# Will this change to a Trainium2 kernel pass its check?

The kernel runs 3 model parts in a row (internlm, longf, tinymoe) on the 8 cores of one Trainium2 chip. It is written with Tile and Bass and kept as a source tree under src/, which a build step joins into one file. The check builds it, runs it in the instruction-level simulator with the race detector on, and compares the outputs with a reference. The source before the change passes.

## The change

~~~diff
--- a/src/common/warm.py
+++ b/src/common/warm.py
@@ -1,3 +1,8 @@
+def start_pe(k, count, bank):
+    k.nc.tensor.wait_ge(k.s.con, 1)
+    rows = k.t.ones.unsqueeze(1).to_broadcast([128, 4, 128])
+    for _ in range(count):
+        k.nc.tensor.matmul(k.bank[bank], k.t.ones, rows, start=True, stop=True)
 def pe(k, count, bank):
     rows = k.t.ident.unsqueeze(1).to_broadcast([128, 4, 128])
     for _ in range(count):
--- a/src/longf/config.py
+++ b/src/longf/config.py
@@ -10,8 +10,9 @@
 SCALE = 0.125
 LOCAL_TILE = ({1: 0, 2: 1}, {4: 0, 3: 1})
 LOCAL_TOKEN = (0, 64, 128, 192, 128, 192, 0, 64)
-LOAD_QKV, LOAD_BO, LOAD_VEC, LOAD_BUP, LOAD_BDOWN = (BEFORE + n for n in (2, 3, 11, 12, 13))
-LOADS = 14
-BIASES = 5
+LOAD_QKV, LOAD_BO, LOAD_VEC, LOAD_BUP, LOAD_BDOWN = (BEFORE + n for n in (2, 6, 14, 15, 16))
+LOAD_BIASES = range(BEFORE + 3, BEFORE + 6)
+LOADS = 17
+B_V, B_Q, B_K = 0, 192, 384
 BIG_O, BIG_UP, BIG_DOWN = 4, 8, 10
 
--- a/src/longf/plan.py
+++ b/src/longf/plan.py
@@ -3,7 +3,7 @@
 from src.common.routes import EIGHT, SIXTEEN
 from src.common.types import BF, F32
 from src.internlm.config import LOADS as BEFORE
-from src.longf.config import BIG_DOWN, BIG_O, BIG_UP, HALF, HEADS, LOAD_QKV
+from src.longf.config import B_K, B_Q, B_V, BIG_DOWN, BIG_O, BIG_UP, HALF, HEADS, LOAD_BO
 PLACES = {
     "q": (R2, (128, 2, 256), BF), "kk": (R2 + 1024, (128, 2, 384), BF), "vv": (R2 + 2560, (128, 3, 192), BF),
     "lx": (R2 + 3712, (128, 2, 2, 3, 128), BF), "lown": (R2 + 8320, (128, 2, 3, 64), BF), "lmix": (R2 + 9088, (64, 3, 256), BF),
@@ -11,27 +11,19 @@
     "x1b": (R2 + 14464, (128, 384), BF), "x1T": (R2 + 15232, (128, 3, 2, 64), BF), "xg": (R2 + 16000, (128, 4, 3, 2, 64), BF), "hid": (R2 + 19072, (128, 6, 256), BF),
     "part2": (R2 + 22144, (128, 2, 768), BF), "got2": (R2 + 28288, (128, 4, 384), BF), "sum2": (R2 + 31360, (128, 2, 384), F32),
     "y1b": (R2 + 34432, (128, 384), BF), "rows": (R2 + 35200, (128, 1536), BF), "vec": (R2 + 38272, (128, 4, 384), BF),
-    "bqk": (R2 + 41344, (128, 4), BF), "bqf": (R2 + 41376, (128, 4), F32), "bn": (R2 + 41408, (128, 6), F32), "mv": (R2 + 41440, (128, 2), F32),
+    "bn": (R2 + 41408, (128, 6), F32), "mv": (R2 + 41440, (128, 2), F32),
     "ln": (R2 + 41472, (128, 8), F32),
     "wq2": (C, (128, 6, 192), BF), "wk2": (C + 2304, (128, 6, 192), BF), "wv2": (C + 4608, (128, 6, 192), BF), "wo2": (C + 6912, (128, 6, 768), BF),
     "wu": (C + 16128, (128, 6, 768), BF), "wd": (C + 25344, (128, 6, 768), BF), "y1": (R2 + 22144, (128, 8, 384), BF),
 }
-LOCAL = "bl bb lk lq ld la lo st pr rs ct xb xf xt xv up ge dn dc dd zz yb".split()
+LOCAL = "lk lq ld la lo st pr rs ct xb xf xt xv up ge dn dc dd zz yb".split()
 REMOTE = ["x2r0", "x2r1", "x2o", "x2h", "x3r", "x4r", "x4b", "y1c", "y1r"]
 SENT = ["x2s", "x2hs", "x3s", "x4s", "x4bs", "y1cs", "y1s"]
 def load_heads(k):
     by_chunk = lambda n: k.ins["longf_" + n].rearrange("(h p c) n -> p h c n", h=2, c=3)
     loads = [(dst.rearrange("p (h c) n -> p h c n", h=2), by_chunk(n)) for dst, n in ((k.t.wq2, "w_q"), (k.t.wk2, "w_k"), (k.t.wv2, "w_v"))]
+    loads += [(k.t.rows[64:65, at : at + 192], k.ins["longf_" + n][:].unsqueeze(0)) for at, n in ((B_V, "b_v"), (B_Q, "b_q"), (B_K, "b_k"))]
     stream.small(k.nc, k.ring, BEFORE, loads)
-def load_biases(k):
-    t, get = k.t, lambda n: k.ins["longf_" + n]
-    loads = [
-        (t.bqk[:, 0:1], get("b_q")[0:128].unsqueeze(1)), (t.bqk[:, 1:2], get("b_k")[0:128].unsqueeze(1)),
-        (t.bqk[0:64, 2:3], get("b_q")[128:192].unsqueeze(1)), (t.bqk[64:128, 2:3], get("b_k")[128:192].unsqueeze(1)),
-        (t.rows[64:65, 0:192], get("b_v")[:].unsqueeze(0)),
-    ]
-    for dst, src in loads:
-        k.nc.scalar.dma_start(dst, src).then_inc(k.s.bl, 16)
 def load_small(k):
     t, ins = k.t, k.ins
     row = lambda n, lo, hi: ins["longf_" + n][lo:hi].unsqueeze(0)
@@ -39,7 +31,7 @@
     for j, n in enumerate(("g_a", "b_a", "g_m", "b_m")):
         loads += [(t.vec[64 * h : 64 * h + 64, j], row(n, HALF * h, HALF * h + HALF).to_broadcast([64, HALF])) for h in range(2)]
     loads += [(t.rows[0:1, 0:768], row("b_up", 0, 768)), (t.rows[32:33, 0:768], row("b_down", 0, 768))]
-    stream.small(k.nc, k.ring, LOAD_QKV + 1, loads)
+    stream.small(k.nc, k.ring, LOAD_BO, loads)
 def load_big(k, j, dst, name, credits):
     src = k.ins["longf_" + name].rearrange("(c p) n -> p c n", p=128)
     stream.large(k.nc, k.big, j, [([(dst[:, c : c + 2], src[:, c : c + 2]) for c in (0, 2, 4)], credits)])
--- a/src/longf/project.py
+++ b/src/longf/project.py
@@ -2,47 +2,40 @@
 from src.common.routes import SIXTEEN
 from src.common.stream import RING
 from src.common.types import ACT, ALU
-from src.longf.config import BIASES, CHUNKS, LOAD_QKV, OWNERS, SCALE
+from src.longf.config import B_K, B_Q, B_V, CHUNKS, LOAD_BIASES, LOAD_QKV, OWNERS, SCALE
 ORDER = (1, 0)
 KBANK, QBANK = (2, 5), (3, 6)
-def bias_dve(k):
-    dve, t = k.nc.vector, k.t
-    dve.wait_ge(k.s.bl, 16 * BIASES)
-    dve.tensor_copy(t.bqf[:, 1:3], t.bqk[:, 1:3])
-    dve.tensor_scalar(t.bqf[:, 0:1], t.bqk[:, 0:1], SCALE, None, ALU.mult).then_inc(k.s.bb, 1)
 def pe(k, n):
     pe, t, s, l = k.nc.tensor, k.t, k.s, ORDER[n]
     if n == 0:
-        for j in range(LOAD_QKV - 2, LOAD_QKV + 1):
+        for j in (*range(LOAD_QKV - 2, LOAD_QKV + 1), *LOAD_BIASES):
             pe.wait_ge(k.ring[j % RING], 16 * (j // RING + 1))
-        pe.wait_ge(s.bl, 16 * BIASES)
         pe.wait_ge(s.ex, 10)
+    ones, row = t.ones[64:65, :], lambda at, lo, hi: t.rows[64:65, at + lo : at + hi]
+    kacc, qacc = k.bank[KBANK[n]], k.bank[QBANK[n]]
+    biases = [(kacc[:, 0:128], row(B_K, 0, 128), ones), (kacc[0:64, 128:256], row(B_Q, 128, 192), ones), (kacc[64:128, 128:256], row(B_K, 128, 192), ones),
+              (qacc[:, 0:128], row(B_Q, 0, 128), ones), (qacc[:, 128:320], ones, row(B_V, 0, 192))]
+    for out, left, right in biases:
+        pe.matmul(out, left, right, start=True, stop=False, skip_group_check=True)
     pe.wait_ge(getattr(s, f"x2r{l}"), SIXTEEN * OWNERS)
     x = [t.lx[:, l, c // 3, c % 3] for c in range(CHUNKS)]
-    acc = k.bank[KBANK[n]]
-    accumulate(pe, acc[:, 0:128], ((t.wk2[:, c, 0:128], x[c]) for c in range(CHUNKS)))
+    accumulate(pe, kacc[:, 0:128], ((t.wk2[:, c, 0:128], x[c]) for c in range(CHUNKS)), new=False)
     for c in range(CHUNKS):
-        pe.matmul(acc[0:64, 128:256], t.wq2[:, c, 128:192], x[c], start=c == 0, stop=c == CHUNKS - 1, skip_group_check=True)
-        last = pe.matmul(acc[64:128, 128:256], t.wk2[:, c, 128:192], x[c], start=c == 0, stop=c == CHUNKS - 1, skip_group_check=True)
+        pe.matmul(kacc[0:64, 128:256], t.wq2[:, c, 128:192], x[c], start=False, stop=c == CHUNKS - 1, skip_group_check=True)
+        last = pe.matmul(kacc[64:128, 128:256], t.wk2[:, c, 128:192], x[c], start=False, stop=c == CHUNKS - 1, skip_group_check=True)
     last.then_inc(s.lk, 1)
-    acc = k.bank[QBANK[n]]
-    accumulate(pe, acc[:, 0:128], ((t.wq2[:, c, 0:128], x[c]) for c in range(CHUNKS)))
-    bias = (t.ones[64:65, :], t.rows[64:65, 0:192])
-    accumulate(pe, acc[:, 128:320], [bias, *((x[c], t.wv2[:, c]) for c in range(CHUNKS))]).then_inc(s.lq, 1)
+    accumulate(pe, qacc[:, 0:128], ((t.wq2[:, c, 0:128], x[c]) for c in range(CHUNKS)), new=False)
+    accumulate(pe, qacc[:, 128:320], ((x[c], t.wv2[:, c]) for c in range(CHUNKS)), new=False).then_inc(s.lq, 1)
 def dve(k, n):
     dve, t, l, acc = k.nc.vector, k.t, ORDER[n], k.bank[KBANK[n]]
     here = slice(128 * l, 128 * l + 128)
-    if n == 0:
-        dve.wait_ge(k.s.bb, 1)
     dve.wait_ge(k.s.lk, n + 1)
-    dve.tensor_scalar(t.kk[:, 0, here], acc[:, 0:128], t.bqf[:, 1:2], None, ALU.add)
-    dve.tensor_scalar(t.q[0:64, 1, here], acc[0:64, 128:256], t.bqf[0:64, 2:3], SCALE, ALU.add, ALU.mult)
-    dve.tensor_scalar(t.kk[0:64, 1, here], acc[64:128, 128:256], t.bqf[64:128, 2:3], None, ALU.add).then_inc(k.s.ld, 1)
+    dve.tensor_copy(t.kk[:, 0, here], acc[:, 0:128])
+    dve.tensor_copy(t.kk[0:64, 1, here], acc[64:128, 128:256])
+    dve.tensor_scalar(t.q[0:64, 1, here], acc[0:64, 128:256], SCALE, None, ALU.mult).then_inc(k.s.ld, 1)
 def act(k, n):
     a, t, l, acc = k.nc.scalar, k.t, ORDER[n], k.bank[QBANK[n]]
-    if n == 0:
-        a.wait_ge(k.s.bb, 1)
     a.wait_ge(k.s.lq, n + 1)
-    a.activation(t.q[:, 0, 128 * l : 128 * l + 128], acc[:, 0:128], ACT.Identity, bias=t.bqf[:, 0:1], scale=SCALE)
+    a.activation(t.q[:, 0, 128 * l : 128 * l + 128], acc[:, 0:128], ACT.Copy, scale=SCALE)
     a.copy(t.vv[:, l], acc[:, 128:320]).then_inc(k.s.la, 1)
 
--- a/src/order/attention.py
+++ b/src/order/attention.py
@@ -13,6 +13,7 @@
     mplan.load_pieces(k, 0, 1)
     k.here = k.nc.sync.partition_id() == 0
 def pe(k):
+    warm.start_pe(k, 8, 6)
     for i in range(2):
         turn.pe(k, i)
         project.pe(k, i, 0, 16, ("wk", "wv"))
@@ -59,7 +60,6 @@
     for b in range(3):
         output.block_pe(k, 0, b)
 def act(k):
-    lplan.load_biases(k)
     k.nc.scalar.preload_act_table_set("natural_log_exp_and_others")
     norm.act(k, 0)
     norm.act(k, 1)
--- a/src/order/longf.py
+++ b/src/order/longf.py
@@ -30,7 +30,6 @@
     for step, u in zip("xxtxttxxtxtt", (10, 11, 10, 12, 11, 12, 13, 14, 13, 15, 14, 15)):
         (attend.exp_act if step == "x" else attend.turned_act)(k, u)
 def dve(k):
-    project.bias_dve(k)
     for n in range(2):
         project.dve(k, n)
     steps = {"m": attend.max_dve, "w": attend.weigh_dve, "o": attend.mixed_dve}
~~~

## Review

No result has been printed yet; the change loads the three biases by the stream ring, in three loads instead of five, drops the semaphores bl and bb, and adds early matmuls from t.ones. How does src/common/stream.py split loads over the ring, and which engine issues them?

~~~text
$ cat -n src/common/stream.py | sed -n '1,17p'
1	RING, BIG, PARTS = 16, 4, 3
2	def semaphores(tc):
3	    return [tc.alloc_semaphore(f"ring{n}") for n in range(RING)], [tc.alloc_semaphore(f"big{n}") for n in range(BIG)]
4	def small(nc, ring, first, loads):
5	    for j, (dst, src) in enumerate(loads, first):
6	        if j >= RING:
7	            nc.sync.wait_ge(ring[j % RING], 16 * (j // RING))
8	        nc.sync.dma_start(dst, src).then_inc(ring[j % RING], 16)
9	def large(nc, big, first, loads):
10	    for j, (parts, credits) in enumerate(loads, first):
11	        assert len(parts) == PARTS
12	        if j >= BIG:
13	            nc.sync.wait_ge(big[j % BIG], 16 * PARTS * (j // BIG))
14	        for sem, value in credits:
15	            nc.sync.wait_ge(sem, value)
16	        for dst, src in parts:
17	            nc.sync.dma_start(dst, src).then_inc(big[j % BIG], 16)
~~~

small() in stream.py issues on nc.sync and waits for load j minus 16 before reusing a ring semaphore. Open hazards: semaphore counts after renumbering, PSUM banks 2, 3, 5, 6, start=True flags, t.ones. Which order do the engines' programs in src/order/attention.py have?

~~~text
$ cat -n src/order/attention.py | sed -n '1,80p'
1	from src.common import consts, warm
2	from src.internlm import attend, gather, heads, norm, output, plan, project, turn
3	from src.longf import handover
4	from src.longf import plan as lplan
5	from src.tinymoe import plan as mplan
6	def sp(k):
7	    plan.load(k)
8	    lplan.load_heads(k)
9	    plan.load_output(k)
10	    lplan.load_output(k)
11	    lplan.load_small(k)
12	    mplan.load_small(k)
13	    mplan.load_pieces(k, 0, 1)
14	    k.here = k.nc.sync.partition_id() == 0
15	def pe(k):
16	    for i in range(2):
17	        turn.pe(k, i)
18	        project.pe(k, i, 0, 16, ("wk", "wv"))
19	    project.pe(k, 0, 0, 16, ("wq",))
20	    turn.pe(k, 2)
21	    project.pe(k, 1, 0, 16, ("wq",))
22	    for i in range(2, 5):
23	        u = 2 * (i - 2)
24	        project.pe(k, i, 0, 3)
25	        if u:
26	            attend.mix_pe(k, u - 1)
27	        heads.pe(k, i - 2)
28	        project.pe(k, i, 3, 8)
29	        attend.scores_pe(k, u)
30	        attend.scores_pe(k, u + 1)
31	        if i < 4:
32	            turn.pe(k, i + 1)
33	        project.pe(k, i, 8, 12)
34	        if i == 4:
35	            heads.pe(k, 3)
36	        attend.turn_pe(k, u)
37	        project.pe(k, i, 12, 16)
38	        attend.mix_pe(k, u)
39	        attend.turn_pe(k, u + 1)
40	    attend.scores_pe(k, 6)
41	    attend.scores_pe(k, 7)
42	    attend.mix_pe(k, 5)
43	    heads.pe(k, 4)
44	    attend.turn_pe(k, 6)
45	    attend.scores_pe(k, 8)
46	    attend.scores_pe(k, 9)
47	    attend.mix_pe(k, 6)
48	    attend.turn_pe(k, 7)
49	    warm.pe(k, 2, 6)
50	    attend.mix_pe(k, 7)
51	    warm.pe(k, 2, 6)
52	    attend.turn_pe(k, 8)
53	    attend.turn_pe(k, 9)
54	    warm.pe(k, 2, 6)
55	    attend.mix_pe(k, 8)
56	    warm.pe(k, 2, 6)
57	    attend.mix_pe(k, 9)
58	    output.begin_pe(k, 0)
59	    for b in range(3):
60	        output.block_pe(k, 0, b)
61	def act(k):
62	    lplan.load_biases(k)
63	    k.nc.scalar.preload_act_table_set("natural_log_exp_and_others")
64	    norm.act(k, 0)
65	    norm.act(k, 1)
66	    norm.act(k, 2)
67	    project.value_act(k, 0)
68	    norm.act(k, 3)
69	    for i in range(2, 5):
70	        u = 2 * (i - 2)
71	        heads.act(k, i - 2)
72	        project.value_act(k, i - 1)
73	        if i == 2:
74	            norm.act(k, 4)
75	        attend.exp_act(k, u)
76	        attend.exp_act(k, u + 1)
77	        if i == 4:
78	            heads.act(k, 3)
79	        attend.turned_act(k, u)
80	        attend.turned_act(k, u + 1)
~~~

The memory of the constants decides what start_pe reads. Where does src/common/consts.py write t.ones, and which increments of s.con follow which writes?

~~~text
$ cat -n src/common/consts.py | sed -n '1,41p'
1	import ml_dtypes
2	import numpy as np
3	from src.common.arena import CONST
4	from src.common.routes import IDS, rank
5	from src.common.types import ALU, BF, F32
6	NEG = -float(2**100)
7	PLACES = {
8	    "ident": (CONST, (128, 128), BF), "ones": (CONST + 256, (128, 128), BF), "causal": (CONST + 512, (128, 128), BF),
9	    "near": (CONST + 768, (128, 128), BF), "far": (CONST + 1024, (128, 128), BF), "zero": (CONST + 1280, (128, 128), BF),
10	    "pair": (CONST + 1536, (128, 128), F32), "pick": (CONST + 2048, (128, 64), BF), "place": (CONST + 2176, (128, 192), BF),
11	    "eps6": (CONST + 2560, (128, 1), F32), "eps5": (CONST + 2592, (128, 1), F32), "quarter": (CONST + 2624, (128, 128), BF),
12	    "rep": (CONST + 2880, (128, 128), BF),
13	}
14	EPS, CAUSAL, PAIR, RANKED, REP = 4, 7, 11, 17, 19
15	def act(k):
16	    k.nc.scalar.dma_start(k.t.ident, k.nc.inline_tensor(np.eye(128, dtype=ml_dtypes.bfloat16), name="identity")[:]).then_inc(k.s.idl, 16)
17	def pool(k):
18	    g, t, con = k.nc.gpsimd, k.t, k.s.con
19	    g.memset(t.ones, 1.0).then_inc(con, 1)
20	    g.memset(t.zero, 0.0).then_inc(con, 1)
21	    g.memset(t.eps6, 1e-6).then_inc(con, 1)
22	    g.memset(t.eps5, 1e-5).then_inc(con, 1)
23	    g.memset(t.pair, 0.0).then_inc(con, 1)
24	    g.memset(t.quarter, 0.25).then_inc(con, 1)
25	    g.wait_ge(con, 6)
26	    g.affine_select(t.causal, t.zero, [[-1, 128]], ALU.is_ge, NEG, base=0, channel_multiplier=1).then_inc(con, 1)
27	    g.affine_select(t.pick, t.ones[:, 0:64], [[-2, 64]], ALU.is_equal, 0.0, base=-1, channel_multiplier=1).then_inc(con, 1)
28	    for n, off in enumerate((0, 64, -64)):
29	        g.wait_ge(con, 8 + n)
30	        g.affine_select(t.pair, t.pair, [[-1, 128]], ALU.not_equal, 0.5, base=off, channel_multiplier=1).then_inc(con, 1)
31	    for arm in g.switch_core_id(n=IDS):
32	        me, way = rank(arm), 1 if rank(arm) < 4 else -1
33	        for mask, sign in ((t.near, way), (t.far, -way)):
34	            g.affine_select(mask, t.zero, [[-sign, 128]], ALU.is_ge, NEG, base=0, channel_multiplier=sign).then_inc(con, 1)
35	        for h in range(2):
36	            g.affine_select(t.place[:, 96 * h : 96 * h + 96], t.ones[:, 0:96], [[-2, 96]], ALU.is_equal, 0.0, base=64 * me - 1 - 64 * h, channel_multiplier=1).then_inc(con, 1)
37	    g.wait_ge(con, RANKED - 2)
38	    for lo, base, sign in ((0, 63, -1), (96, -64, 1)):
39	        g.affine_select(t.place[:, lo : lo + 96], t.place[:, lo : lo + 96], [[0, 96]], ALU.is_ge, 0.0, base=base, channel_multiplier=sign).then_inc(con, 1)
40	    for h in range(2):
41	        g.affine_select(t.rep[:, 64 * h : 64 * h + 64], t.ones[:, 0:64], [[-1, 64]], ALU.is_equal, 0.0, base=0, channel_multiplier=1).then_inc(con, 1)
~~~

Pool sets t.ones first, and each of its writes in consts.py lines 19 to 41 raises con by 1. The file src/longf/project.py holds the changed matmuls. Which lines did the old source have around accumulate, banks and waits?

~~~text
$ cat -n src/longf/project.py | sed -n '1,47p'
1	from src.common.matmul import accumulate
2	from src.common.routes import SIXTEEN
3	from src.common.stream import RING
4	from src.common.types import ACT, ALU
5	from src.longf.config import BIASES, CHUNKS, LOAD_QKV, OWNERS, SCALE
6	ORDER = (1, 0)
7	KBANK, QBANK = (2, 5), (3, 6)
8	def bias_dve(k):
9	    dve, t = k.nc.vector, k.t
10	    dve.wait_ge(k.s.bl, 16 * BIASES)
11	    dve.tensor_copy(t.bqf[:, 1:3], t.bqk[:, 1:3])
12	    dve.tensor_scalar(t.bqf[:, 0:1], t.bqk[:, 0:1], SCALE, None, ALU.mult).then_inc(k.s.bb, 1)
13	def pe(k, n):
14	    pe, t, s, l = k.nc.tensor, k.t, k.s, ORDER[n]
15	    if n == 0:
16	        for j in range(LOAD_QKV - 2, LOAD_QKV + 1):
17	            pe.wait_ge(k.ring[j % RING], 16 * (j // RING + 1))
18	        pe.wait_ge(s.bl, 16 * BIASES)
19	        pe.wait_ge(s.ex, 10)
20	    pe.wait_ge(getattr(s, f"x2r{l}"), SIXTEEN * OWNERS)
21	    x = [t.lx[:, l, c // 3, c % 3] for c in range(CHUNKS)]
22	    acc = k.bank[KBANK[n]]
23	    accumulate(pe, acc[:, 0:128], ((t.wk2[:, c, 0:128], x[c]) for c in range(CHUNKS)))
24	    for c in range(CHUNKS):
25	        pe.matmul(acc[0:64, 128:256], t.wq2[:, c, 128:192], x[c], start=c == 0, stop=c == CHUNKS - 1, skip_group_check=True)
26	        last = pe.matmul(acc[64:128, 128:256], t.wk2[:, c, 128:192], x[c], start=c == 0, stop=c == CHUNKS - 1, skip_group_check=True)
27	    last.then_inc(s.lk, 1)
28	    acc = k.bank[QBANK[n]]
29	    accumulate(pe, acc[:, 0:128], ((t.wq2[:, c, 0:128], x[c]) for c in range(CHUNKS)))
30	    bias = (t.ones[64:65, :], t.rows[64:65, 0:192])
31	    accumulate(pe, acc[:, 128:320], [bias, *((x[c], t.wv2[:, c]) for c in range(CHUNKS))]).then_inc(s.lq, 1)
32	def dve(k, n):
33	    dve, t, l, acc = k.nc.vector, k.t, ORDER[n], k.bank[KBANK[n]]
34	    here = slice(128 * l, 128 * l + 128)
35	    if n == 0:
36	        dve.wait_ge(k.s.bb, 1)
37	    dve.wait_ge(k.s.lk, n + 1)
38	    dve.tensor_scalar(t.kk[:, 0, here], acc[:, 0:128], t.bqf[:, 1:2], None, ALU.add)
39	    dve.tensor_scalar(t.q[0:64, 1, here], acc[0:64, 128:256], t.bqf[0:64, 2:3], SCALE, ALU.add, ALU.mult)
40	    dve.tensor_scalar(t.kk[0:64, 1, here], acc[64:128, 128:256], t.bqf[64:128, 2:3], None, ALU.add).then_inc(k.s.ld, 1)
41	def act(k, n):
42	    a, t, l, acc = k.nc.scalar, k.t, ORDER[n], k.bank[QBANK[n]]
43	    if n == 0:
44	        a.wait_ge(k.s.bb, 1)
45	    a.wait_ge(k.s.lq, n + 1)
46	    a.activation(t.q[:, 0, 128 * l : 128 * l + 128], acc[:, 0:128], ACT.Identity, bias=t.bqf[:, 0:1], scale=SCALE)
47	    a.copy(t.vv[:, l], acc[:, 128:320]).then_inc(k.s.la, 1)
~~~

The old project.py finished columns 0:128 before starting 128:256. Hazards: pending start flags sharing a bank, banks 2, 3, 5, 6 rewritten before x2r, ring counts. What does accumulate do with new?

~~~text
$ cat -n src/common/matmul.py | sed -n '1,5p'
1	def accumulate(pe, out, pairs, new=True, done=True):
2	    pairs = list(pairs)
3	    for n, (left, right) in enumerate(pairs):
4	        last = pe.matmul(out, left, right, start=new and n == 0, stop=done and n == len(pairs) - 1, skip_group_check=True)
5	    return last
~~~

The meaning of start=True for other columns of the same bank has not been shown. Which pages in docs/ describe the start flag, pending zero or the zero region of PSUM?

~~~text
$ grep -rnE 'zero region|zero_region|pending|start=True|accumulation group|start flag|start_tensor' docs
(library or docs, not printed)
~~~

docs/trainium-docs/memories/02-psum.md lines 105 to 173 say that a start clears written marks over the whole bank in the touched quadrants. What does the page say happens when a first start follows another open group?

~~~text
$ cat -n docs/trainium-docs/memories/02-psum.md | sed -n '120,175p'
(library or docs, not printed)
~~~

The page says a later start in the same bank and quadrant clears earlier marks, so the next start=False matmul overwrites, without an error when the check is skipped; the size of the biases has not been shown. Does src/ name other users of the bias names, of LOAD_BO, LOAD_VEC, LOAD_BUP, LOAD_BDOWN, or of the removed tiles?

~~~text
$ grep -rnE 'LOAD_BO|LOAD_VEC|LOAD_BUP|LOAD_BDOWN|LOAD_QKV|BIASES|bqk|bqf|s\.b[lb]\b|t\.rows|load_biases|bias_dve' src
src/order/longf.py:33:    project.bias_dve(k)
src/order/attention.py:62:    lplan.load_biases(k)
src/longf/config.py:13:LOAD_QKV, LOAD_BO, LOAD_VEC, LOAD_BUP, LOAD_BDOWN = (BEFORE + n for n in (2, 3, 11, 12, 13))
src/longf/config.py:15:BIASES = 5
src/longf/output.py:5:from src.longf.config import BIG_O, CHUNKS, FIRST_UNIT, HALF, HEADS, LOAD_BO, LOAD_VEC, OWNERS, UNITS
src/longf/output.py:8:    pe.wait_ge(k.ring[LOAD_BO % RING], 16 * (LOAD_BO // RING + 1))
src/longf/output.py:15:        pe.matmul(y[h], t.ones[0:1, 0:64], t.rows[0:1, 768 + HALF * h : 768 + HALF * h + HALF], start=True, stop=False, skip_group_check=True)
src/longf/output.py:28:    for j in range(LOAD_VEC - 7, LOAD_VEC + 1):
src/longf/mlp.py:6:from src.longf.config import BIG_DOWN, BIG_UP, CHUNKS, FIRST_UNIT, HALF, HIDDEN, LOAD_BDOWN, LOAD_BUP, MATES, UNITS
src/longf/mlp.py:28:        pe.wait_ge(k.ring[LOAD_BUP % RING], 16 * (LOAD_BUP // RING + 1))
src/longf/mlp.py:34:        pe.matmul(acc[:, 256 * f : 256 * f + 256], t.rows[0:1, lo : lo + 128], ones, start=f == 0, stop=False, skip_group_check=True)
src/longf/mlp.py:55:            pe.wait_ge(k.ring[LOAD_BDOWN % RING], 16 * (LOAD_BDOWN // RING + 1))
src/longf/mlp.py:58:            pe.matmul(y[:, lo:hi], t.quarter[32:33, :], t.rows[32:33, lo:hi], start=True, stop=False, skip_group_check=True)
src/longf/project.py:5:from src.longf.config import BIASES, CHUNKS, LOAD_QKV, OWNERS, SCALE
src/longf/project.py:8:def bias_dve(k):
src/longf/project.py:10:    dve.wait_ge(k.s.bl, 16 * BIASES)
src/longf/project.py:11:    dve.tensor_copy(t.bqf[:, 1:3], t.bqk[:, 1:3])
src/longf/project.py:12:    dve.tensor_scalar(t.bqf[:, 0:1], t.bqk[:, 0:1], SCALE, None, ALU.mult).then_inc(k.s.bb, 1)
src/longf/project.py:16:        for j in range(LOAD_QKV - 2, LOAD_QKV + 1):
src/longf/project.py:18:        pe.wait_ge(s.bl, 16 * BIASES)
src/longf/project.py:30:    bias = (t.ones[64:65, :], t.rows[64:65, 0:192])
src/longf/project.py:36:        dve.wait_ge(k.s.bb, 1)
src/longf/project.py:38:    dve.tensor_scalar(t.kk[:, 0, here], acc[:, 0:128], t.bqf[:, 1:2], None, ALU.add)
src/longf/project.py:39:    dve.tensor_scalar(t.q[0:64, 1, here], acc[0:64, 128:256], t.bqf[0:64, 2:3], SCALE, ALU.add, ALU.mult)
src/longf/project.py:40:    dve.tensor_scalar(t.kk[0:64, 1, here], acc[64:128, 128:256], t.bqf[64:128, 2:3], None, ALU.add).then_inc(k.s.ld, 1)
src/longf/project.py:44:        a.wait_ge(k.s.bb, 1)
src/longf/project.py:46:    a.activation(t.q[:, 0, 128 * l : 128 * l + 128], acc[:, 0:128], ACT.Identity, bias=t.bqf[:, 0:1], scale=SCALE)
src/longf/plan.py:6:from src.longf.config import BIG_DOWN, BIG_O, BIG_UP, HALF, HEADS, LOAD_QKV
src/longf/plan.py:14:    "bqk": (R2 + 41344, (128, 4), BF), "bqf": (R2 + 41376, (128, 4), F32), "bn": (R2 + 41408, (128, 6), F32), "mv": (R2 + 41440, (128, 2), F32),
src/longf/plan.py:26:def load_biases(k):
src/longf/plan.py:29:        (t.bqk[:, 0:1], get("b_q")[0:128].unsqueeze(1)), (t.bqk[:, 1:2], get("b_k")[0:128].unsqueeze(1)),
src/longf/plan.py:30:        (t.bqk[0:64, 2:3], get("b_q")[128:192].unsqueeze(1)), (t.bqk[64:128, 2:3], get("b_k")[128:192].unsqueeze(1)),
src/longf/plan.py:31:        (t.rows[64:65, 0:192], get("b_v")[:].unsqueeze(0)),
src/longf/plan.py:34:        k.nc.scalar.dma_start(dst, src).then_inc(k.s.bl, 16)
src/longf/plan.py:38:    loads = [(t.rows[0:1, 768:1536], row("b_o", 0, 768))]
src/longf/plan.py:41:    loads += [(t.rows[0:1, 0:768], row("b_up", 0, 768)), (t.rows[32:33, 0:768], row("b_down", 0, 768))]
src/longf/plan.py:42:    stream.small(k.nc, k.ring, LOAD_QKV + 1, loads)
~~~

The grep shows uses of the removed names. Which lines of src/ raise or wait on ex?

~~~text
$ grep -rnE 's\.(ex|rc|nm|pt|te|me|mx|sc|ve|pv)\b' src
src/tinymoe/gates.py:17:    pe.wait_ge(s.me, FIRST_UNIT + UNITS)
src/tinymoe/plan.py:27:        return [(s.pv, 10), (s.x2hs, EIGHT * 3)]
src/internlm/output.py:15:        pe.wait_ge(s.ex, UNITS - 1)
src/internlm/output.py:17:        pe.wait_ge(s.ex, UNITS + 6)
src/internlm/project.py:10:        pe.wait_ge(k.s.ve, i - 1)
src/internlm/project.py:47:    a.activation(t.v[:, i], k.bank[2 + i % 2][:, 384:512], ACT.Copy, scale=t.rms[:, i : i + 1]).then_inc(k.s.ve, 1)
src/internlm/attend.py:14:        free = [(k.s.ex, u - 1)] if u >= 2 else []
src/internlm/attend.py:16:        free = [] if g == 0 else [(k.s.ve, TILES)]
src/internlm/attend.py:26:    free = [(k.s.ex, 9)] if u == 9 else [(k.s.te, u), (k.s.ke, min(u // GROUP + 1, 3))]
src/internlm/attend.py:32:    softmax.mix_pe(k, u, k.bank[7][:, 0:128], [k.t.v[:, j] for j in range(i + 1)], [(k.s.ve, i + 1), (k.s.me, u)])
src/internlm/heads.py:8:        pe.wait_ge(k.s.te, 2 * i)
src/internlm/gather.py:7:        g.wait_ge(s.me, GROUP * (i + 1))
src/common/softmax.py:10:    last.then_inc(k.s.sc, 1)
src/common/softmax.py:12:    k.nc.vector.wait_ge(k.s.sc, u + 1)
src/common/softmax.py:13:    k.nc.vector.tensor_reduce(k.t.stat[:, u, 0:1], s[:, 0:n], X, ALU.max, negate=True).then_inc(k.s.mx, 1)
src/common/softmax.py:17:        act.wait_ge(k.s.nm, u - 1)
src/common/softmax.py:18:    act.wait_ge(k.s.mx, u + 1)
src/common/softmax.py:19:    act.activation(k.t.p[:, u % 2, 0:n], s[:, 0:n], ACT.Exp, bias=k.t.stat[:, u, 0:1], accum_out=k.t.stat[:, u, 1:2]).then_inc(k.s.ex, 1)
src/common/softmax.py:22:    dve.wait_ge(k.s.ex, u + 1)
src/common/softmax.py:23:    dve.reciprocal(k.t.stat[:, u, 2:3], k.t.stat[:, u, 1:2]).then_inc(k.s.rc, 1)
src/common/softmax.py:25:        dve.wait_ge(k.s.pt, u - 1)
src/common/softmax.py:26:    dve.wait_ge(k.s.rc, u + 1)
src/common/softmax.py:27:    dve.tensor_scalar(k.t.pn[:, u % 2, 0:n], k.t.p[:, u % 2, 0:n], k.t.stat[:, u, 2:3], None, ALU.mult).then_inc(k.s.nm, 1)
src/common/softmax.py:32:    pe.wait_ge(k.s.nm, u + 1)
src/common/softmax.py:35:    last.then_inc(k.s.pt, 1)
src/common/softmax.py:38:        engine.wait_ge(k.s.pv, u - 1)
src/common/softmax.py:39:    engine.wait_ge(k.s.pt, u + 1)
src/common/softmax.py:41:    copy(k.t.pT[:, u % 2, 0:n], bank[:, 0:n]).then_inc(k.s.te, 1)
src/common/softmax.py:46:    pe.wait_ge(k.s.te, u + 1)
src/common/softmax.py:47:    accumulate(pe, mix, ((v, k.t.pT[:, u % 2, 128 * j : 128 * j + 128]) for j, v in enumerate(values))).then_inc(k.s.pv, 1)
src/common/softmax.py:49:    engine.wait_ge(k.s.pv, u + 1)
src/common/softmax.py:51:    copy(dst, mix).then_inc(k.s.me, 1)
src/longf/output.py:10:    pe.wait_ge(s.ex, FIRST_UNIT + UNITS)
src/longf/mlp.py:10:    pe.wait_ge(s.te, FIRST_UNIT + UNITS)
src/longf/mlp.py:30:        pe.wait_ge(s.me, FIRST_UNIT + UNITS)
src/longf/project.py:19:        pe.wait_ge(s.ex, 10)
src/longf/attend.py:15:        free = {2: [(k.s.ys, 2)], 3: [(k.s.te, FIRST_UNIT)], 4: [(k.s.ex, u - 3)], 5: [(k.s.ex, u - 3)]}.get(u - FIRST_UNIT, [])
src/longf/attend.py:28:    softmax.turn_pe(k, u, where(u)[2], k.bank16[4 - 2 * (u % 2)], [(k.s.te, u - 1)])
src/longf/attend.py:35:    softmax.mix_pe(k, u, mix_bank(k, u), [k.t.vv[:, j, 64 * h : 64 * h + 64] for j in range(n // 128)], [(k.s.me, max(u - 1, FIRST_UNIT))])
src/longf/scatter.py:7:        g.wait_ge(s.me, FIRST_UNIT + UNITS)
~~~

The inputs of the longf layer decide whether a lost bias shows. How large are the longf biases and weights in reference.py?

~~~text
$ cat -n reference.py | sed -n '1,80p'
1	"""3 layers in a row; each one after the first takes a block of the output before it, and every output is returned.
2	1. One InternLM2-1.8B layer on a 640-token prompt: the attention half.
3	2. One Longformer-base layer on 512 positions.
4	3. The expert half of one PowerMoE-3B layer on 96 tokens.
5	"""
6	import jax
7	import jax.numpy as jnp
8	kernel_name = 'stack_internlm_longf_tinymoe'
9	
10	def _draw(key, shape, scale, shift):
11	    return (shift + scale * jax.random.normal(key, shape, jnp.float32)).astype(jnp.bfloat16)
12	
13	def _angles(first, count, width, base):
14	    steps = base ** (-jnp.arange(0, width, 2, dtype=jnp.float32) / width)
15	    return jnp.arange(first, first + count, dtype=jnp.float32)[:, None] * steps[None, :]
16	
17	def _gates(key, tokens, experts, picks):
18	    logits = jax.random.normal(key, (tokens, experts), jnp.float32)
19	    cut = jnp.sort(logits, axis=-1)[:, experts - picks][:, None]
20	    return jax.nn.softmax(jnp.where(logits >= cut, logits, -jnp.inf), axis=-1)
21	
22	def setup_inputs():
23	    ks = jax.random.split(jax.random.key(0), 31)
24	    return {'internlm_x': _draw(ks[0], (640, 2048), 1.0, 0.0), 'internlm_g_a': _draw(ks[1], (2048,), 0.1, 1.0), 'internlm_w_q': _draw(ks[2], (2048, 2048), 0.028726, 0.0), 'internlm_w_k': _draw(ks[3], (2048, 1024), 0.028726, 0.0), 'internlm_w_v': _draw(ks[4], (2048, 1024), 0.022097, 0.0), 'internlm_w_o': _draw(ks[5], (2048, 2048), 0.044194, 0.0), 'internlm_cos': jnp.cos(_angles(0, 640, 128, 1000000.0)).astype(jnp.bfloat16), 'internlm_sin': jnp.sin(_angles(0, 640, 128, 1000000.0)).astype(jnp.bfloat16), 'longf_w_q': _draw(ks[8], (768, 768), 0.04691, 0.0), 'longf_b_q': _draw(ks[9], (768,), 0.1, 0.0), 'longf_w_k': _draw(ks[10], (768, 768), 0.04691, 0.0), 'longf_b_k': _draw(ks[11], (768,), 0.1, 0.0), 'longf_w_v': _draw(ks[12], (768, 768), 0.036084, 0.0), 'longf_b_v': _draw(ks[13], (768,), 0.1, 0.0), 'longf_w_o': _draw(ks[14], (768, 768), 0.072169, 0.0), 'longf_b_o': _draw(ks[15], (768,), 0.
25	
26	def _rms(v, gain, eps):
27	    return v * jax.lax.rsqrt(jnp.mean(v * v, axis=-1, keepdims=True) + eps) * gain
28	
29	def _turn_internlm(v, cos, sin):
30	    n = cos.shape[-1]
31	    lo, hi, rest = (v[..., :n].copy(), v[..., n:2 * n].copy(), v[..., 2 * n:].copy())
32	    return jnp.concatenate([lo * cos - hi * sin, hi * cos + lo * sin, rest], axis=-1)
33	
34	def _ln(v, gain, bias, eps):
35	    c = v - jnp.mean(v, axis=-1, keepdims=True)
36	    return c * jax.lax.rsqrt(jnp.mean(c * c, axis=-1, keepdims=True) + eps) * gain + bias
37	
38	def _internlm(x, g_a, w_q, w_k, w_v, w_o, cos, sin):
39	    x, g_a, w_q, w_k, w_v, w_o, cos, sin = (a.astype(jnp.float32) for a in (x, g_a, w_q, w_k, w_v, w_o, cos, sin))
40	    h = _rms(x, g_a, 1e-06)
41	    q = (h @ w_q).reshape(640, 8, 2, 128)
42	    k = (h @ w_k).reshape(640, 8, 128)
43	    val = (h @ w_v).reshape(640, 8, 128)
44	    q = _turn_internlm(q, cos[:, None, None, :], sin[:, None, None, :])
45	    k = _turn_internlm(k, cos[:, None, :], sin[:, None, :])
46	    s = jnp.einsum('tkge,rke->kgtr', q, k) * 0.088388348
47	    gap = jnp.arange(640)[:, None] - jnp.arange(640)[None, :]
48	    s = jnp.where(gap >= 0, s, -jnp.inf)
49	    mix = jnp.einsum('kgtr,rke->tkge', jax.nn.softmax(s, axis=-1), val).reshape(640, 2048)
50	    y = mix @ w_o
51	    x = x + y
52	    return x.astype(jnp.bfloat16)
53	
54	def _longf(x, w_q, b_q, w_k, b_k, w_v, b_v, w_o, b_o, g_a, b_a, w_up, b_up, w_down, b_down, g_m, b_m):
55	    x, w_q, b_q, w_k, b_k, w_v, b_v, w_o, b_o, g_a, b_a, w_up, b_up, w_down, b_down, g_m, b_m = (a.astype(jnp.float32) for a in (x, w_q, b_q, w_k, b_k, w_v, b_v, w_o, b_o, g_a, b_a, w_up, b_up, w_down, b_down, g_m, b_m))
56	    q = (x @ w_q + b_q).reshape(512, 12, 1, 64)
57	    k = (x @ w_k + b_k).reshape(512, 12, 64)
58	    val = (x @ w_v + b_v).reshape(512, 12, 64)
59	    s = jnp.einsum('tkge,rke->kgtr', q, k) * 0.125
60	    gap = jnp.arange(512)[:, None] - jnp.arange(512)[None, :]
61	    s = jnp.where(jnp.abs(gap) <= 128, s, -jnp.inf)
62	    mix = jnp.einsum('kgtr,rke->tkge', jax.nn.softmax(s, axis=-1), val).reshape(512, 768)
63	    y = mix @ w_o + b_o
64	    x = _ln(x + y, g_a, b_a, 1e-05)
65	    pre = x @ w_up + b_up
66	    hid = jax.nn.gelu(pre, approximate=True)
67	    y = hid @ w_down + b_down
68	    x = _ln(x + y, g_m, b_m, 1e-05)
69	    return x.astype(jnp.bfloat16)
70	
71	def _tinymoe(x, g_m, w_gate, w_up, w_down, gates):
72	    x, g_m, w_gate, w_up, w_down, gates = (a.astype(jnp.float32) for a in (x, g_m, w_gate, w_up, w_down, gates))
73	    h = _rms(x, g_m, 1e-06)
74	    hid = jax.nn.silu(jnp.einsum('td,xdf->xtf', h, w_gate)) * jnp.einsum('td,xdf->xtf', h, w_up)
75	    y = jnp.einsum('tx,xtd->td', gates, jnp.einsum('xtf,xfd->xtd', hid, w_down))
76	    x = x + y
77	    return x.astype(jnp.bfloat16)
78	
79	def reference(internlm_x, internlm_g_a, internlm_w_q, internlm_w_k, internlm_w_v, internlm_w_o, internlm_cos, internlm_sin, longf_w_q, longf_b_q, longf_w_k, longf_b_k, longf_w_v, longf_b_v, longf_w_o, longf_b_o, longf_g_a, longf_b_a, longf_w_up, longf_b_up, longf_w_down, longf_b_down, longf_g_m, longf_b_m, tinymoe_g_m, tinymoe_w_gate, tinymoe_w_up, tinymoe_w_down, tinymoe_gates):
80	    y0 = _internlm(internlm_x, internlm_g_a, internlm_w_q, internlm_w_k, internlm_w_v, internlm_w_o, internlm_cos, internlm_sin)
~~~

reference.py line 24 draws longf_b_q with scale 0.1. Bank 5 and 6 reads by exp_act end with s.ex; turns of banks are in src/internlm/attend.py. Which banks do scores, turns and mixes take, so that the s.ex wait of 10 covers banks 2, 3, 5 and 6?

~~~text
$ cat -n src/internlm/attend.py | sed -n '1,35p'
1	from src.common import softmax
2	from src.internlm.config import GROUP, TILES
3	def where(k, u):
4	    i, g = u // GROUP, u % GROUP
5	    if i < TILES - 1:
6	        return i, g, 128 * (i + 1), k.bank[5 + g], k.bank16[4]
7	    two = k.every[:, 0:2] if g == 0 else k.every[:, 2:4]
8	    return i, g, 640, two.rearrange("p b n -> p (b n)"), k.bank16[1 if g else 4]
9	def scores_pe(k, u):
10	    i, g, n, s, _ = where(k, u)
11	    if g == 0:
12	        k.nc.tensor.wait_ge(k.s.ke, i + 1)
13	    if u < 8:
14	        free = [(k.s.ex, u - 1)] if u >= 2 else []
15	    else:
16	        free = [] if g == 0 else [(k.s.ve, TILES)]
17	    q, keys = k.t.qkT[:, g, 128 * i : 128 * i + 128], k.t.qkT[:, 2]
18	    softmax.scores_pe(k, u, s, [(q, keys[:, lo : min(lo + 512, n)], lo) for lo in range(0, n, 512)], [(k.t.causal, n - 128)], free)
19	def max_dve(k, u):
20	    softmax.max_dve(k, u, where(k, u)[3], where(k, u)[2])
21	def exp_act(k, u):
22	    softmax.exp_act(k, u, where(k, u)[3], where(k, u)[2])
23	def weigh_dve(k, u):
24	    softmax.weigh_dve(k, u, where(k, u)[2])
25	def turn_pe(k, u):
26	    free = [(k.s.ex, 9)] if u == 9 else [(k.s.te, u), (k.s.ke, min(u // GROUP + 1, 3))]
27	    softmax.turn_pe(k, u, where(k, u)[2], where(k, u)[4], free)
28	def turned_act(k, u):
29	    softmax.turned(k, u, where(k, u)[2], where(k, u)[4], k.nc.scalar)
30	def mix_pe(k, u):
31	    i = u // GROUP
32	    softmax.mix_pe(k, u, k.bank[7][:, 0:128], [k.t.v[:, j] for j in range(i + 1)], [(k.s.ve, i + 1), (k.s.me, u)])
33	def mixed_dve(k, u):
34	    i, g = u // GROUP, u % GROUP
35	    softmax.mixed(k, u, k.bank[7][:, 0:128], k.t.mine[:, i, 128 * g : 128 * g + 128], k.nc.vector)
~~~

Does the changed kernel fail by the start flags of banks 2, 3, 5 and 6?

## Verdict

1. The change loads b_v, b_q and b_k into t.rows row 64 by the sync ring and adds them by five start=True matmuls ahead of the x2r wait.
2. Start flags: before, project.py finished columns 0:128 before 128:256 was started. Now kacc 0:128 gets B_K, then the starts on kacc[0:64, 128:256] and kacc[64:128, 128:256] clear the marks of the whole bank in their quadrants. In qacc, the V start at 128:320 clears the marks left by B_Q at 0:128. The following accumulate(new=False) on 0:128 therefore overwrites both biases. skip_group_check is set, so no error is raised (02-psum.md lines 156 and 173).
3. Columns 128:256 and 128:320 keep their biases. The lost b_k adds one constant per query, which softmax cancels. The lost b_q (scale 0.1, reference.py line 24) is missing from 128 of 192 query dimensions and changes the scores.
4. Banks: the kept ex wait of 10 follows the exp of unit 9 on banks 2 and 3, and of units 6 and 7 on 5 and 6. Closed for the units.
5. Ring: stream.py waits for load j minus 16, and users take their numbers from config. Closed for the order of loads; the race detector's own rule was not read.
6. start_pe: consts.py raises con first after t.ones. Closed.
7. Open: the numeric scale of ACT.Copy.

Forecast: wrong values.

## The check

~~~text
tile_stack_internlm_longf_tinymoe.py: 44 modules, 1523 lines
Relative error of output 0 in the simulator: 3.439e-03
Relative error of output 1 in the simulator: 3.979e-02
Relative error of output 2 in the simulator: 4.183e-02
E   AssertionError: relative error 3.979459e-02 > 2e-2 in output 1
E   assert 0.039794586520126775 < 0.02
1 failed
~~~

## Finding the cause

The run showed a relative error of 3.98e-02 in output 1 against a bound of 2e-2, so the answer of wrong values held and output 0 stayed at 3.4e-03. Which exact lines of the changed src/longf/project.py issue the five starts?

~~~text
$ cat -n src/longf/project.py | sed -n '1,40p'
1	from src.common.matmul import accumulate
2	from src.common.routes import SIXTEEN
3	from src.common.stream import RING
4	from src.common.types import ACT, ALU
5	from src.longf.config import B_K, B_Q, B_V, CHUNKS, LOAD_BIASES, LOAD_QKV, OWNERS, SCALE
6	ORDER = (1, 0)
7	KBANK, QBANK = (2, 5), (3, 6)
8	def pe(k, n):
9	    pe, t, s, l = k.nc.tensor, k.t, k.s, ORDER[n]
10	    if n == 0:
11	        for j in (*range(LOAD_QKV - 2, LOAD_QKV + 1), *LOAD_BIASES):
12	            pe.wait_ge(k.ring[j % RING], 16 * (j // RING + 1))
13	        pe.wait_ge(s.ex, 10)
14	    ones, row = t.ones[64:65, :], lambda at, lo, hi: t.rows[64:65, at + lo : at + hi]
15	    kacc, qacc = k.bank[KBANK[n]], k.bank[QBANK[n]]
16	    biases = [(kacc[:, 0:128], row(B_K, 0, 128), ones), (kacc[0:64, 128:256], row(B_Q, 128, 192), ones), (kacc[64:128, 128:256], row(B_K, 128, 192), ones),
17	              (qacc[:, 0:128], row(B_Q, 0, 128), ones), (qacc[:, 128:320], ones, row(B_V, 0, 192))]
18	    for out, left, right in biases:
19	        pe.matmul(out, left, right, start=True, stop=False, skip_group_check=True)
20	    pe.wait_ge(getattr(s, f"x2r{l}"), SIXTEEN * OWNERS)
21	    x = [t.lx[:, l, c // 3, c % 3] for c in range(CHUNKS)]
22	    accumulate(pe, kacc[:, 0:128], ((t.wk2[:, c, 0:128], x[c]) for c in range(CHUNKS)), new=False)
23	    for c in range(CHUNKS):
24	        pe.matmul(kacc[0:64, 128:256], t.wq2[:, c, 128:192], x[c], start=False, stop=c == CHUNKS - 1, skip_group_check=True)
25	        last = pe.matmul(kacc[64:128, 128:256], t.wk2[:, c, 128:192], x[c], start=False, stop=c == CHUNKS - 1, skip_group_check=True)
26	    last.then_inc(s.lk, 1)
27	    accumulate(pe, qacc[:, 0:128], ((t.wq2[:, c, 0:128], x[c]) for c in range(CHUNKS)), new=False)
28	    accumulate(pe, qacc[:, 128:320], ((x[c], t.wv2[:, c]) for c in range(CHUNKS)), new=False).then_inc(s.lq, 1)
29	def dve(k, n):
30	    dve, t, l, acc = k.nc.vector, k.t, ORDER[n], k.bank[KBANK[n]]
31	    here = slice(128 * l, 128 * l + 128)
32	    dve.wait_ge(k.s.lk, n + 1)
33	    dve.tensor_copy(t.kk[:, 0, here], acc[:, 0:128])
34	    dve.tensor_copy(t.kk[0:64, 1, here], acc[64:128, 128:256])
35	    dve.tensor_scalar(t.q[0:64, 1, here], acc[0:64, 128:256], SCALE, None, ALU.mult).then_inc(k.s.ld, 1)
36	def act(k, n):
37	    a, t, l, acc = k.nc.scalar, k.t, ORDER[n], k.bank[QBANK[n]]
38	    a.wait_ge(k.s.lq, n + 1)
39	    a.activation(t.q[:, 0, 128 * l : 128 * l + 128], acc[:, 0:128], ACT.Copy, scale=SCALE)
40	    a.copy(t.vv[:, l], acc[:, 128:320]).then_inc(k.s.la, 1)
~~~

Line 19 of src/longf/project.py gives start=True to each of the five bias matmuls of lines 16 and 17, three in kacc and two in qacc. With a start for just the first matmul of each bank, does output 1 come back under the bound of 2e-2?

The message names output 1 with a relative error of 3.98e-02 against 2e-2. In src/longf/project.py line 19 each bias matmul has start=True. A start clears the written marks of the whole bank in the quadrants it writes. In kacc, B_K goes to columns 0:128, and then the two starts on 128:256 clear the marks of all four quadrants. In qacc, B_Q goes to 0:128, and the V start on 128:320 clears its marks. At lines 22 and 27 the first start=False matmul on 0:128 then overwrites the bias. The loss of b_k is a constant per query, which softmax cancels; the loss of b_q changes the weights. Line 19 with the list of lines 16 and 17 set it off, since the old code finished 0:128 before the next start.

~~~diff
--- a/src/longf/project.py
+++ b/src/longf/project.py
@@ -15,8 +15,8 @@
     kacc, qacc = k.bank[KBANK[n]], k.bank[QBANK[n]]
     biases = [(kacc[:, 0:128], row(B_K, 0, 128), ones), (kacc[0:64, 128:256], row(B_Q, 128, 192), ones), (kacc[64:128, 128:256], row(B_K, 128, 192), ones),
               (qacc[:, 0:128], row(B_Q, 0, 128), ones), (qacc[:, 128:320], ones, row(B_V, 0, 192))]
-    for out, left, right in biases:
-        pe.matmul(out, left, right, start=True, stop=False, skip_group_check=True)
+    for b, (out, left, right) in enumerate(biases):
+        pe.matmul(out, left, right, start=b in (0, 3), stop=False, skip_group_check=True)
     pe.wait_ge(getattr(s, f"x2r{l}"), SIXTEEN * OWNERS)
     x = [t.lx[:, l, c // 3, c % 3] for c in range(CHUNKS)]
     accumulate(pe, kacc[:, 0:128], ((t.wk2[:, c, 0:128], x[c]) for c in range(CHUNKS)), new=False)
~~~

The kernel likely passes: the first bias matmul of each bank clears the marks over all four quadrants, the later ones find clear marks and overwrite, and every bias stays in its columns until the products add onto it. Outputs 1 and 2 should fall below 2e-2.

~~~text
tile_stack_internlm_longf_tinymoe.py: 44 modules, 1523 lines
Relative error of output 0 in the simulator: 3.439e-03
Relative error of output 1 in the simulator: 5.694e-03
Relative error of output 2 in the simulator: 6.728e-03
1 passed
~~~

## Why

In src/longf/project.py the change issued five bias matmuls with start=True, three into kacc and two into qacc, ahead of the products. By docs/trainium-docs/memories/02-psum.md, a start=True matmul in the simulator clears the has_written bits of its full bank in the 32-partition quadrants that its output touches, and a start=False matmul overwrites where the bit is clear. The later starts thus cleared the bits of columns 0:128, and the first product there overwrote the bias. Output 1 had a relative error of 3.98e-02 against 2e-2. With start=True on just the first bias matmul of each bank it was 5.69e-03, and the check passed. These runs do not separate kacc from qacc. In these banks, what failed was a start between a bias and its products in the same quadrants; what held was no such start in between.

Read before the verdict: src/common/stream.py:1-17, src/order/attention.py:1-80, src/common/consts.py:1-41, src/longf/project.py:1-47, src/common/matmul.py:1-5, docs/trainium-docs/memories/02-psum.md:120-175, reference.py:1-80, src/internlm/attend.py:1-35.
